# Will this change to a Trainium2 kernel pass its check?

The kernel runs 3 model parts in a row (unet, mamba780, pythia1b) on the 8 cores of one Trainium2 chip. It is written with Tile and Bass and kept as a source tree under src/, which a build step joins into one file. The check builds it, runs it in the instruction-level simulator with the race detector on, and compares the outputs with a reference. The source before the change passes.

## The change

~~~diff
--- a/src/common/consts.py
+++ b/src/common/consts.py
@@ -44,5 +44,7 @@
     v.tensor_reduce(m["sel4"], m["identf"].rearrange("p (g k) -> p k g", g=4), AX.X, ALU.add).then_inc(s.dve)
     v.wait_ge(s.dve, n.dve + 10)
     v.tensor_copy(m["sel4b"], m["sel4"]).then_inc(s.dve)
-    return n._replace(dve=n.dve + 11, pool=n.pool + 11)
+    v.wait_ge(s.pool, n.pool + 10)
+    v.tensor_copy(m["trib"], m["tri"]).then_inc(s.dve)
+    return n._replace(dve=n.dve + 12, pool=n.pool + 11)
 
--- a/src/mamba/config.py
+++ b/src/mamba/config.py
@@ -11,5 +11,5 @@
 }
 GA, GO, TV, TP = 0, 12, 15, 27
 ORDER = (2, 0, 1)
-PG, Z, DT, U, WO, END = 33, 39, 45, 51, 57, 58
+PG, Z, DT, U, WO, END = 34, 40, 46, 52, 58, 59
 
--- a/src/mamba/plan.py
+++ b/src/mamba/plan.py
@@ -2,6 +2,7 @@
 D = 168064
 S = 5120
 V = 69824
+C = 209312
 ROWS = [
     ("mz", 51200, (128, 12, 392), BF16, U_IN, M_PROJ),
     ("mu", 60608, (128, 12, 384), BF16, U_IN, M_PROJ),
@@ -37,6 +38,8 @@
     ("elr", S + 960, (128, 3, 6), F32, M_PROJ, M_SSD),
     ("dte", S + 1056, (128, 3, 6), F32, M_PROJ, M_SSD),
     ("ec", S + 1152, (128, 3, 6), F32, M_PROJ, M_SSD),
+    ("dAb", C, (128, 2, 18), BF16, M_PROJ, M_SSD),
+    ("trib", C + 96, (128, 128), BF16, U_IN, M_SSD),
     ("vT", S + 1312, (128, 3, 384), BF16, M_PROJ, M_SSD),
     ("vdt", S + 3616, (128, 3, 384), BF16, M_PROJ, M_SSD),
     ("vs", S + 5920, (128, 3, 384), BF16, M_PROJ, M_SSD),
@@ -49,9 +52,9 @@
     ("ys", V + 4352, (128, 3, 400), BF16, M_SSD, M_SSD),
     ("Y2", 40960, (128, 8, 386), BF16, M_PROJ, M_OUT),
     ("Y0", D + 12288, (128, 8, 386), BF16, M_SSD, M_OUT),
-    ("Y1", 60608, (128, 8, 386), BF16, M_SSD, M_OUT),
-    ("xres", 66784, (128, 3, 192), BF16, M_SSD, M_OUT),
-    ("yo", 67936, (128, 3, 192), BF16, M_SSD, M_OUT),
+    ("Y1", D + 18464, (128, 8, 386), BF16, M_SSD, M_OUT),
+    ("xres", C + 352, (128, 3, 192), BF16, M_SSD, M_OUT),
+    ("yo", C + 1504, (128, 3, 192), BF16, M_SSD, M_OUT),
     ("Z2", 27648, (128, 8, 192), BF16, M_OUT, P_LN),
     ("Z0", 30720, (128, 8, 192), BF16, M_OUT, P_LN),
     ("Z1", 0, (128, 8, 192), BF16, M_OUT, P_LN),
--- a/src/mamba/proj.py
+++ b/src/mamba/proj.py
@@ -2,7 +2,7 @@
 from src.common.kit import ACT, ALU
 from src.mamba import prenorm
 from src.mamba.config import DT, PG, U, Z
-PE_END, ACT_END, DVE_END, POOL_END = 22, 26, 29, 3
+PE_END, ACT_END, DVE_END, POOL_END = 22, 26, 32, 3
 Z_PE, Z_ACT, Z_DVE = {2: 4, 0: 6, 1: 8}, {2: 3, 0: 5, 1: 6}, {2: 2, 0: 4, 1: 5}
 Z_BANK = {2: 2, 0: 3, 1: 4}
 def weights(kit, first):
@@ -35,7 +35,9 @@
     for i, bank in enumerate(banks):
         for h in range(3):
             ps = kit.ps[bank][:, 128 * h : 128 * h + 128]
-            nc.tensor.matmul(ps, m["dA"][:, b, 3 * i + h : 3 * i + h + 1].to_broadcast([128, 128]), m["tri"], start=True, stop=False)
+            for half in range(2):
+                col = 6 * b + 3 * i + h
+                nc.tensor.matmul(ps, m["dAb"][:, half, col : col + 1].to_broadcast([128, 128]), m["trib"], start=half == 0, stop=False)
             mm = nc.tensor.matmul(ps, m["identb"], m["fence"], start=False, stop=True)
         mm.then_inc(kit.s.pe)
 def run_pe(kit, n, xg_at):
@@ -65,22 +67,23 @@
         mm = pe.matmul(kit.ps[7][:, part], m["uS"][:, 3, part], m["uS"][:, 4, part], start=True, stop=True)
     mm.then_inc(s.pe)
     turn(kit, 5, 3, (0, 1))
+    tile(kit, 1, m["mu"], 128)
     dve(7)
     flat = m["dA"].rearrange("p b h -> p (b h)")
     pe.matmul(kit.ps[6][:, 0:18], m["tri"], flat, start=True, stop=True)
     pe.matmul(kit.ps[6][:, 32:50], m["onesf"][:, 0:1].to_broadcast([128, 128]), flat, start=True, stop=True).then_inc(s.pe)
-    tile(kit, 1, m["mu"], 128)
     dve(8)
     act(3)
     conv(kit, 2, 0)
     act(6)
+    dve(11)
     decays(kit, (3, 4), 2)
     tile(kit, 0, m["mu"], 256)
     dve(12)
     conv(kit, 1, 1)
     act(21)
     turn(kit, 2, 0, (0, 1, 2))
-    dve(20)
+    dve(23)
     act(11)
     conv(kit, 5, 2)
     act(22)
@@ -98,7 +101,7 @@
         dve(Z_DVE[b])
         a.activation(m["sz"][:, b], kit.ps[Z_BANK[b]][:, 0:384], ACT.Silu, scale=m["rst"][:, b : b + 1]).then_inc(s.act)
     def by_position(group, bank, k):
-        dve(23 + 3 * k)
+        dve(26 + 3 * k)
         a.copy(m["vT"][:, :, 128 * k : 128 * k + 128], kit.psb(bank)[:, 0:384].rearrange("p (b c) -> p b c", b=3)).then_inc(s.act)
     silu_conv(5, 5, 3)
     silu_gate(2)
@@ -116,7 +119,7 @@
     pe(11)
     a.copy(m["pn"].rearrange("p b c -> p (b c)"), kit.psb(5)[:, 0:256]).then_inc(s.act)
     flat = lambda name: m[name].rearrange("p b h -> p (b h)")
-    dve(11)
+    dve(15)
     a.activation(flat("ec"), kit.ps[6][:, 32:50], ACT.Exp).then_inc(s.act)
     a.activation(flat("elr"), flat("lr"), ACT.Exp).then_inc(s.act)
     a.activation(flat("dte"), flat("dte"), ACT.Exp).then_inc(s.act)
@@ -167,17 +170,22 @@
     v.tensor_tensor(m["dA"], m["dt"], m["aneg"].unsqueeze(1).to_broadcast([128, 3, 6]), ALU.mult).then_inc(s.dve)
     scaled(9, 0, 0)
     flat = lambda name: m[name].rearrange("p b h -> p (b h)")
-    pe(12)
+    v.tensor_copy(m["dAb"][:, 0], flat("dA")).then_inc(s.dve)
+    v.wait_ge(s.dve, n.dve + 9)
+    v.tensor_tensor(flat("dx"), flat("dA"), m["dAb"][:, 0], ALU.subtract).then_inc(s.dve)
+    v.wait_ge(s.dve, n.dve + 10)
+    v.tensor_copy(m["dAb"][:, 1], flat("dx")).then_inc(s.dve)
+    scaled(12, 1, 1)
+    pe(13)
     v.tensor_copy(flat("lr"), kit.ps[6][:, 0:18]).then_inc(s.dve)
     v.tensor_scalar_mul(flat("nlr"), kit.ps[6][:, 0:18], -1.0).then_inc(s.dve)
-    v.wait_ge(s.dve, n.dve + 9)
+    v.wait_ge(s.dve, n.dve + 13)
     v.tensor_tensor(flat("dte"), kit.ps[6][:, 32:50], flat("lr"), ALU.subtract).then_inc(s.dve)
-    scaled(13, 1, 1)
     act(14)
     v.tensor_tensor(m["dte"], m["dte"], m["dt"], ALU.mult).then_inc(s.dve)
     links(kit, 2, 0, n.act + 14)
     scaled(17, 0, 2)
-    v.wait_ge(s.dve, n.dve + 13)
+    v.wait_ge(s.dve, n.dve + 16)
     factors(0, 2, 19)
     factors(1, 1, 21)
     factors(2, 5, 22)
--- a/src/pythia/config.py
+++ b/src/pythia/config.py
@@ -17,5 +17,5 @@
 }
 PARAMS = (("g_a", 16), ("b_a", 16), ("g_m", 16), ("b_m", 16), ("b_o", 16), ("b_down", 16), ("b_up", 8))
 GA, BA, GM, BM, BO, BD, BU = 0, 16, 32, 48, 64, 80, 96
-K, V, QKV, UP, OUT, DOWN, END = 32, 58, 59, 62, 66, 67, 70
+K, V, QKV, UP, OUT, DOWN, END = 32, 33, 59, 62, 66, 67, 70
 
--- a/src/schedule.py
+++ b/src/schedule.py
@@ -18,11 +18,11 @@
     mamba_weights.params(kit)
     stream.hold(kit, recv[2], 64)
     pythia_weights.cache(kit, "pK", K)
+    pythia_weights.cache(kit, "pV", V)
     pythia_weights.parameters(kit)
     stream.hold(kit, recv[2], 112)
     mamba_weights.run(kit)
     stream.hold(kit, recv[5], 48)
-    pythia_weights.cache(kit, "pV", V)
     pythia_weights.first(kit)
 def unet(kit, n):
     n = consts.build(kit, n)
--- a/src/unet/conv.py
+++ b/src/unet/conv.py
@@ -85,7 +85,7 @@
     n = groupnorm.moments(kit, n._replace(pe=n.pe + 4, act=n.act + 1, dve=at + 1), 0, 2)
     gain, shift = ((G2, B2), (G3, B3))[rnd - 1]
     n = groupnorm.affine(kit, n, m["pc"][:, gain], m["pc"][:, shift], m["aff"][:, rnd], banks[4], EPS, IDLE[rnd - 1])
-    pe_warm.warm(kit, IDLE[rnd - 1], 14)
+    pe_warm.warm(kit, IDLE[rnd - 1], 16)
     g.wait_ge(s.dve, n.dve)
     share.affine(kit, rnd)
     return n._replace(sent=n.sent + (144 if rnd == 2 else 96))
--- a/src/unet/intake.py
+++ b/src/unet/intake.py
@@ -11,25 +11,24 @@
         v.memset(ap, 0.0).then_inc(s.dve)
     nc.tensor.wait_ge(s.pool, consts.IDENT)
     nc.tensor.wait_ge(s.ring[X], 16)
-    for lo, hi, ps in ((0, 128, main), (128, 160, rem)):
+    for lo, hi, ps in ((128, 160, rem), (0, 128, main)):
         for b in range(4):
             mm = nc.tensor.transpose(ps[:, 128 * b : 128 * b + 128], m["xo"][:, b, lo:hi], m["identb"])
         mm.then_inc(s.pe)
-    for group, dst, ps in ((1, m["hs"][:, 0:512], main), (2, m["hr"], rem)):
+    for group, dst, ps in ((1, m["hr"], rem), (2, m["hs"][:, 0:512], main)):
         a.wait_ge(s.pe, n.pe + group)
         a.copy(dst, ps).then_inc(s.act)
     v.wait_ge(s.dve, n.dve + 1)
     v.wait_ge(s.act, n.act + 1)
+    v.bn_stats(m["bn"][0:32, 1, 0:6], m["hr"]).then_inc(s.dve)
+    v.wait_ge(s.act, n.act + 2)
     v.bn_stats(m["bn"][:, 0, 0:6], m["hs"][:, 0:512]).then_inc(s.dve)
-    v.wait_ge(s.act, n.act + 2)
-    v.bn_stats(m["bn"][0:32, 1, 0:6], m["hr"]).then_inc(s.dve)
-    for count, send in ((1, share.main), (2, share.rem)):
-        g.wait_ge(s.act, n.act + count)
-        for i in range(2):
-            send(kit, 0, i)
-    n = n._replace(pe=n.pe + 2, act=n.act + 2, dve=n.dve + 5, sent=n.sent + 64)
-    n = groupnorm.moments(kit, n, 0, 1)
-    return groupnorm.moments(kit, n, 1, 1)
+    g.wait_ge(s.act, n.act + 2)
+    share.rem(kit, 0, 0)
+    share.main(kit, 0, 0)
+    n = n._replace(pe=n.pe + 2, act=n.act + 2, dve=n.dve + 5, sent=n.sent + 32)
+    n = groupnorm.moments(kit, n, 1, 1)
+    return groupnorm.moments(kit, n, 0, 1)
 def parameters(kit, n):
     nc, m, s = kit.nc, kit.m, kit.s
     v, k = nc.vector, len(PARAMS)
@@ -64,9 +63,11 @@
     n = groupnorm.affine(kit, n, m["pc"][:, G1], m["pc"][:, B1], m["aff"][:, 0], kit.ps[7][:, 256:264], EPS, 1)
     g.wait_ge(s.dve, n.dve)
     share.affine(kit, 0)
+    share.rem(kit, 0, 1)
+    share.main(kit, 0, 1)
     kit.core["gpsimd"] = g.partition_id()
-    n = head_parameters(kit, n._replace(sent=n.sent + 32))
-    pe_warm.warm(kit, 1, 14)
+    n = head_parameters(kit, n._replace(sent=n.sent + 64))
+    pe_warm.warm(kit, 1, 20)
     n = share.normalize(kit, n, 0)
     n = share.silu(kit, n, 0)
     g.wait_ge(s.dve, n.dve)
--- a/src/unet/weights.py
+++ b/src/unet/weights.py
@@ -22,6 +22,8 @@
 def convs(kit):
     begin(kit)
     conv(kit, "c1", C1)
+    for lane in range(3):
+        stream.hold(kit, kit.s.recv[lane], 32)
     conv(kit, "c2", C2)
 def heads(kit, name, at):
     core, loads = kit.core["sync"], []
~~~

## Review

The diff renumbers waits in src/mamba/proj.py and adds the tiles dAb and trib. This read starts from the hunks of that file, asking which increments each DVE, PE and ACT wait counts.

~~~text
$ cat -n src/mamba/proj.py | sed -n '1,80p'
1	from src.common import exchange
2	from src.common.kit import ACT, ALU
3	from src.mamba import prenorm
4	from src.mamba.config import DT, PG, U, Z
5	PE_END, ACT_END, DVE_END, POOL_END = 22, 26, 29, 3
6	Z_PE, Z_ACT, Z_DVE = {2: 4, 0: 6, 1: 8}, {2: 3, 0: 5, 1: 6}, {2: 2, 0: 4, 1: 5}
7	Z_BANK = {2: 2, 0: 3, 1: 4}
8	def weights(kit, first):
9	    for load in range(first, first + 6):
10	        kit.nc.tensor.wait_ge(kit.s.ring[load % 8], 16 * (load // 8 + 1))
11	def tile(kit, bank, w, lo, xg_at=None):
12	    nc, m, s = kit.nc, kit.m, kit.s
13	    for t in range(12):
14	        if xg_at is not None:
15	            nc.tensor.wait_ge(s.dve, xg_at + t)
16	        mm = nc.tensor.matmul(kit.ps[bank][:, 0:384], w[:, t, lo : lo + 128], m["xg"][:, t], start=t == 0, stop=t == 11)
17	    mm.then_inc(s.pe)
18	def gate(kit, b):
19	    nc, m = kit.nc, kit.m
20	    for t in range(12):
21	        mm = nc.tensor.matmul(kit.ps[Z_BANK[b]][:, 0:390], m["xg"][:, t, 128 * b : 128 * b + 128], m["mz"][:, t, 0:390], start=t == 0, stop=t == 11)
22	    mm.then_inc(kit.s.pe)
23	def conv(kit, bank, k):
24	    nc, m = kit.nc, kit.m
25	    for j in range(4):
26	        mm = nc.tensor.matmul(kit.ps[bank][:, 0:384], m["dg"][:, 4 * k + j], m["up"][:, k, j : j + 384], start=j == 0, stop=j == 3)
27	    mm.then_inc(kit.s.pe)
28	def turn(kit, bank, k, chunks):
29	    nc, m = kit.nc, kit.m
30	    for i, b in enumerate(chunks):
31	        mm = nc.tensor.transpose(kit.psb(bank)[:, 128 * i : 128 * i + 128], m["uS"][:, k, 128 * b : 128 * b + 128], m["identb"])
32	    mm.then_inc(kit.s.pe)
33	def decays(kit, banks, b):
34	    nc, m = kit.nc, kit.m
35	    for i, bank in enumerate(banks):
36	        for h in range(3):
37	            ps = kit.ps[bank][:, 128 * h : 128 * h + 128]
38	            nc.tensor.matmul(ps, m["dA"][:, b, 3 * i + h : 3 * i + h + 1].to_broadcast([128, 128]), m["tri"], start=True, stop=False)
39	            mm = nc.tensor.matmul(ps, m["identb"], m["fence"], start=False, stop=True)
40	        mm.then_inc(kit.s.pe)
41	def run_pe(kit, n, xg_at):
42	    nc, m, s = kit.nc, kit.m, kit.s
43	    pe = nc.tensor
44	    act, dve = (lambda k: pe.wait_ge(s.act, n.act + k)), (lambda k: pe.wait_ge(s.dve, n.dve + k))
45	    weights(kit, PG)
46	    act(0)
47	    tile(kit, 0, m["mpg"], 0, xg_at)
48	    prenorm.row(kit, n._replace(pe=n.pe + 1))
49	    tile(kit, 1, m["mpg"], 128)
50	    weights(kit, Z)
51	    weights(kit, DT)
52	    gate(kit, 2)
53	    dve(1)
54	    conv(kit, 5, 3)
55	    gate(kit, 0)
56	    dve(3)
57	    act(1)
58	    conv(kit, 6, 4)
59	    gate(kit, 1)
60	    weights(kit, U)
61	    tile(kit, 0, m["mu"], 0)
62	    act(4)
63	    for b in range(3):
64	        part = slice(128 * b, 128 * b + 128)
65	        mm = pe.matmul(kit.ps[7][:, part], m["uS"][:, 3, part], m["uS"][:, 4, part], start=True, stop=True)
66	    mm.then_inc(s.pe)
67	    turn(kit, 5, 3, (0, 1))
68	    dve(7)
69	    flat = m["dA"].rearrange("p b h -> p (b h)")
70	    pe.matmul(kit.ps[6][:, 0:18], m["tri"], flat, start=True, stop=True)
71	    pe.matmul(kit.ps[6][:, 32:50], m["onesf"][:, 0:1].to_broadcast([128, 128]), flat, start=True, stop=True).then_inc(s.pe)
72	    tile(kit, 1, m["mu"], 128)
73	    dve(8)
74	    act(3)
75	    conv(kit, 2, 0)
76	    act(6)
77	    decays(kit, (3, 4), 2)
78	    tile(kit, 0, m["mu"], 256)
79	    dve(12)
80	    conv(kit, 1, 1)
~~~

Lines 1-80 gave the PE order up to conv(kit, 1, 1) but not the DVE and ACT order, so the count question is still half open. This read continues in src/mamba/proj.py from the remaining hunks: which statement makes each ACT and DVE increment?

~~~text
$ cat -n src/mamba/proj.py | sed -n '80,158p'
80	    conv(kit, 1, 1)
81	    act(21)
82	    turn(kit, 2, 0, (0, 1, 2))
83	    dve(20)
84	    act(11)
85	    conv(kit, 5, 2)
86	    act(22)
87	    turn(kit, 1, 1, (0, 1, 2))
88	    act(24)
89	    turn(kit, 5, 2, (0, 1, 2))
90	def run_act(kit, n):
91	    nc, m, s = kit.nc, kit.m, kit.s
92	    a = nc.scalar
93	    pe, dve = (lambda k: a.wait_ge(s.pe, n.pe + k)), (lambda k: a.wait_ge(s.dve, n.dve + k))
94	    def silu_conv(group, bank, k):
95	        pe(group)
96	        a.activation(m["uS"][:, k], kit.ps[bank][:, 0:384], ACT.Silu).then_inc(s.act)
97	    def silu_gate(b):
98	        dve(Z_DVE[b])
99	        a.activation(m["sz"][:, b], kit.ps[Z_BANK[b]][:, 0:384], ACT.Silu, scale=m["rst"][:, b : b + 1]).then_inc(s.act)
100	    def by_position(group, bank, k):
101	        dve(23 + 3 * k)
102	        a.copy(m["vT"][:, :, 128 * k : 128 * k + 128], kit.psb(bank)[:, 0:384].rearrange("p (b c) -> p b c", b=3)).then_inc(s.act)
103	    silu_conv(5, 5, 3)
104	    silu_gate(2)
105	    silu_conv(7, 6, 4)
106	    silu_gate(0)
107	    silu_gate(1)
108	    dve(5)
109	    a.activation(m["dl"], m["dx"], ACT.Abs).then_inc(s.act)
110	    a.wait_ge(s.act, n.act + 7)
111	    a.activation(m["dl"], m["dl"], ACT.Exp, scale=-1.0).then_inc(s.act)
112	    a.wait_ge(s.act, n.act + 8)
113	    a.activation(m["dl"], m["dl"], ACT.Ln, bias=1.0).then_inc(s.act)
114	    pe(10)
115	    a.copy(m["gT"].rearrange("p b t -> p (b t)"), kit.ps[7][:, 0:384]).then_inc(s.act)
116	    pe(11)
117	    a.copy(m["pn"].rearrange("p b c -> p (b c)"), kit.psb(5)[:, 0:256]).then_inc(s.act)
118	    flat = lambda name: m[name].rearrange("p b h -> p (b h)")
119	    dve(11)
120	    a.activation(flat("ec"), kit.ps[6][:, 32:50], ACT.Exp).then_inc(s.act)
121	    a.activation(flat("elr"), flat("lr"), ACT.Exp).then_inc(s.act)
122	    a.activation(flat("dte"), flat("dte"), ACT.Exp).then_inc(s.act)
123	    fades(kit, n, 2, (15, 16), (3, 4))
124	    silu_conv(14, 2, 0)
125	    silu_conv(18, 1, 1)
126	    by_position(19, 2, 0)
127	    silu_conv(20, 5, 2)
128	    by_position(21, 1, 1)
129	    by_position(22, 5, 2)
130	def fades(kit, n, b, groups, banks):
131	    a, m, s = kit.nc.scalar, kit.m, kit.s
132	    for i in range(2):
133	        a.wait_ge(s.pe, n.pe + groups[i])
134	        for h in range(3):
135	            bias = m["nlr"][:, b, 3 * i + h : 3 * i + h + 1]
136	            a.activation(m["fd"][:, 3 * i + h], kit.ps[banks[i]][:, 128 * h : 128 * h + 128], ACT.Exp, bias=bias).then_inc(s.act)
137	def links(kit, b, slot, act):
138	    v, m, s = kit.nc.vector, kit.m, kit.s
139	    for h in range(6):
140	        v.wait_ge(s.act, act + 1 + h)
141	        v.tensor_tensor(m["lk"][:, slot, h], m["fd"][:, h], m["gT"][:, b], ALU.mult).then_inc(s.dve)
142	def run_dve(kit, n):
143	    nc, m, s = kit.nc, kit.m, kit.s
144	    v = nc.vector
145	    pe, act = (lambda k: v.wait_ge(s.pe, n.pe + k)), (lambda k: v.wait_ge(s.act, n.act + k))
146	    def scaled(group, bank, k):
147	        pe(group)
148	        v.tensor_tensor(m["up"][:, k, 3:387], kit.ps[bank][:, 0:384], m["rbc"], ALU.mult).then_inc(s.dve)
149	    def step(b):
150	        pe(Z_PE[b])
151	        v.scalar_tensor_tensor(m["dx"][:, b], kit.ps[Z_BANK[b]][:, 384:390], m["rst"][:, b : b + 1], m["dtb"], ALU.mult, ALU.add).then_inc(s.dve)
152	    def factors(k, bank, group):
153	        pe(group)
154	        for b, dst, f in ((0, m["vde"][:, 0], "dte"), (1, m["vde"][:, 1], "dte"), (2, m["vdt"][:, 2], "dt")):
155	            out = dst[:, 128 * k : 128 * k + 128].rearrange("p (h e) -> p h e", h=2)
156	            val = kit.psb(bank)[:, 128 * b : 128 * b + 128].rearrange("p (h e) -> p h e", h=2)
157	            v.tensor_tensor(out, val, m[f][:, b, 2 * k : 2 * k + 2].unsqueeze(2).to_broadcast([128, 2, 64]), ALU.mult).then_inc(s.dve)
158	    act(1)
~~~

Lines 80-158 gave the ACT order and the helpers of run_dve, but after these helpers only act(1) on line 158 was shown, so the DVE numbers stay open. This read goes on from there: where do the new copies fall, and which DVE number does each scaled, links and factors get?

~~~text
$ cat -n src/mamba/proj.py | sed -n '158,215p'
158	    act(1)
159	    scaled(1, 0, 3)
160	    step(2)
161	    scaled(3, 1, 4)
162	    step(0)
163	    step(1)
164	    act(9)
165	    v.scalar_tensor_tensor(m["dt"], m["dx"], 0.0, m["dl"], ALU.max, ALU.add).then_inc(s.dve)
166	    v.wait_ge(s.dve, n.dve + 6)
167	    v.tensor_tensor(m["dA"], m["dt"], m["aneg"].unsqueeze(1).to_broadcast([128, 3, 6]), ALU.mult).then_inc(s.dve)
168	    scaled(9, 0, 0)
169	    flat = lambda name: m[name].rearrange("p b h -> p (b h)")
170	    pe(12)
171	    v.tensor_copy(flat("lr"), kit.ps[6][:, 0:18]).then_inc(s.dve)
172	    v.tensor_scalar_mul(flat("nlr"), kit.ps[6][:, 0:18], -1.0).then_inc(s.dve)
173	    v.wait_ge(s.dve, n.dve + 9)
174	    v.tensor_tensor(flat("dte"), kit.ps[6][:, 32:50], flat("lr"), ALU.subtract).then_inc(s.dve)
175	    scaled(13, 1, 1)
176	    act(14)
177	    v.tensor_tensor(m["dte"], m["dte"], m["dt"], ALU.mult).then_inc(s.dve)
178	    links(kit, 2, 0, n.act + 14)
179	    scaled(17, 0, 2)
180	    v.wait_ge(s.dve, n.dve + 13)
181	    factors(0, 2, 19)
182	    factors(1, 1, 21)
183	    factors(2, 5, 22)
184	def run_pool(kit, n):
185	    kit.nc.gpsimd.wait_ge(kit.s.pe, n.pe + 17)
186	    exchange.grant(kit, 1, [kit.m["Y2"], kit.m["Y0"], kit.m["Y1"]])
187	    for k in range(3):
188	        kit.nc.gpsimd.wait_ge(kit.s.act, n.act + (23, 25, 26)[k])
189	        skip(kit, 2, slice(128 * k, 128 * k + 128), 2 * k, 2)
190	def skip(kit, b, cols, head, count):
191	    m, f = kit.m, kit.m["skp"][:, head : head + count].unsqueeze(2).to_broadcast([128, count, 64])
192	    heads = lambda ap: ap.rearrange("p (h e) -> p h e", h=count)
193	    kit.nc.gpsimd.tensor_tensor(heads(m["vs"][:, b, cols]), heads(m["vT"][:, b, cols]), f, ALU.mult).then_inc(kit.s.pool)
194	def run(kit, n, xg_at):
195	    run_pe(kit, n, xg_at)
196	    run_act(kit, n)
197	    run_dve(kit, n)
198	    run_pool(kit, n)
199	    return n._replace(pe=n.pe + PE_END, act=n.act + ACT_END, dve=n.dve + DVE_END, pool=n.pool + POOL_END)
~~~

Lines 158-199 answer it: DVE increment 7 writes dA, and the inserted copy (increment 9) reads dA after pe(9) with no DVE wait of its own. Other hazards are the bytes of dAb, trib, Y1, xres and yo, the ring slots for pV, the recv holds before c2 and the trib copy. Do the docs say whether one engine orders a read after its own write?

~~~text
$ grep -rnE '(same engine|same-engine|own engine|in order|pipelin|race detect|happens.before|program order)' docs
(library or docs, not printed)
~~~

The grep pointed to docs/trainium-docs/engines/02-vector-engine.md, lines 313-354: the page warns that a Vector drain does not make a read after the engine's own write safe, and speaks of held instructions. This read opens those lines: does the drain order the write of dA and the copy into dAb?

~~~text
$ cat -n docs/trainium-docs/engines/02-vector-engine.md | sed -n '310,362p'
(library or docs, not printed)
~~~

Line 325 says that the drain does not protect a Vector read of what the engine has just written. Whether the race detector accepts such a pair is still open. This grep asks where the library defines how the detector orders two accesses of one engine.

~~~text
$ grep -rnE '(race_detect|RaceDetect|detect_race|same engine|same-engine|unwaited)' lib/concourse
(library or docs, not printed)
~~~

The grep pointed to lib/concourse/race_detector.pyi, line 1 on, as the stub of the library's race detector. Since the dA copy hangs on the rule for two accesses of one engine, this read asks whether that stub says that program order on one engine is enough or a semaphore wait is needed.

~~~text
$ cat -n lib/concourse/race_detector.pyi | sed -n '1,75p'
(library or docs, not printed)
~~~

Lines 1-75 of the stub showed the exception classes but no rule for one engine's read after its own write. This grep, over all of lib/concourse, asks whether any text says when one engine's unsynchronized read after its own write is reported.

~~~text
$ grep -rnE '(read.after.write|RAW hazard|\bRAW\b|program order|own writes?|back-to-back|intervening|on one engine|in-order)' lib/concourse
(library or docs, not printed)
~~~

The grep lines showed no detector rule, so whether the missing wait is reported stays open, with the waits on lines 166, 173 and 180 as evidence of need. The byte hazard from the plan hunks comes next: who lies at C = 209312 and at Y1's new place, D + 18464, while dAb, trib, xres, yo and Y1 live?

~~~text
$ cat -n src/mamba/plan.py | sed -n '1,75p'
1	from src.common.arena import BF16, F32, M_OUT, M_PRE, M_PROJ, M_SSD, P_LN, U_AT, U_IN, U_O
2	D = 168064
3	S = 5120
4	V = 69824
5	ROWS = [
6	    ("mz", 51200, (128, 12, 392), BF16, U_IN, M_PROJ),
7	    ("mu", 60608, (128, 12, 384), BF16, U_IN, M_PROJ),
8	    ("mpg", V, (128, 12, 256), BF16, U_IN, M_PROJ),
9	    ("mwo", 76928, (128, 24, 192), BF16, U_IN, M_OUT),
10	    ("G0", 30720, (128, 10, 512), BF16, U_O, M_SSD),
11	    ("y0n", D, (128, 4, 1536), BF16, M_SSD, M_OUT),
12	    ("xg", D + 12288, (128, 12, 384), BF16, M_PRE, M_PROJ),
13	    ("up", D + 21504, (128, 5, 388), BF16, M_PROJ, M_PROJ),
14	    ("uS", D + 25408, (128, 5, 384), BF16, M_PROJ, M_SSD),
15	    ("sz", D + 29248, (128, 3, 384), BF16, M_PROJ, M_SSD),
16	    ("rbc", D + 31552, (128, 384), F32, M_PRE, M_PROJ),
17	    ("t1", D + 33088, (128, 384), F32, M_SSD, M_SSD),
18	    ("yb", D + 34624, (128, 384), BF16, M_SSD, M_SSD),
19	    ("sqb", 40960, (128, 10, 384), BF16, M_PRE, M_PRE),
20	    ("dup", D, (128, 384), BF16, M_PRE, M_PRE),
21	    ("dg", 0, (128, 20, 128), BF16, M_PRE, M_PROJ),
22	    ("mrows", 50560, (128, 128), BF16, U_IN, M_PRE),
23	    ("pm", S, (128, 36), F32, M_PRE, M_SSD),
24	    ("rst", S + 160, (128, 3), F32, M_PRE, M_PROJ),
25	    ("mrs", S + 192, (128, 3, 2), F32, M_OUT, M_OUT),
26	    ("dtb", 50816, (128, 6), BF16, U_IN, M_PROJ),
27	    ("alog", 50848, (128, 6), BF16, U_IN, M_PROJ),
28	    ("skp", 50880, (128, 6), BF16, U_IN, M_SSD),
29	    ("aneg", S + 320, (128, 6), F32, M_PRE, M_PROJ),
30	    ("wts", S + 352, (128, 10), BF16, M_PRE, M_PRE),
31	    ("dx", S + 384, (128, 3, 6), F32, M_PROJ, M_PROJ),
32	    ("dl", S + 480, (128, 3, 6), F32, M_PROJ, M_PROJ),
33	    ("dt", S + 576, (128, 3, 6), F32, M_PROJ, M_SSD),
34	    ("dA", S + 672, (128, 3, 6), F32, M_PROJ, M_SSD),
35	    ("lr", S + 768, (128, 3, 6), F32, M_PROJ, M_SSD),
36	    ("nlr", S + 864, (128, 3, 6), F32, M_PROJ, M_SSD),
37	    ("elr", S + 960, (128, 3, 6), F32, M_PROJ, M_SSD),
38	    ("dte", S + 1056, (128, 3, 6), F32, M_PROJ, M_SSD),
39	    ("ec", S + 1152, (128, 3, 6), F32, M_PROJ, M_SSD),
40	    ("vT", S + 1312, (128, 3, 384), BF16, M_PROJ, M_SSD),
41	    ("vdt", S + 3616, (128, 3, 384), BF16, M_PROJ, M_SSD),
42	    ("vs", S + 5920, (128, 3, 384), BF16, M_PROJ, M_SSD),
43	    ("fd", S + 8224, (128, 6, 128), BF16, M_PROJ, M_SSD),
44	    ("lk", 47136, (128, 2, 6, 128), BF16, M_PROJ, M_SSD),
45	    ("vde", V, (128, 2, 384), BF16, M_SSD, M_SSD),
46	    ("pn", V + 1536, (128, 2, 128), BF16, M_SSD, M_SSD),
47	    ("gT", V + 2048, (128, 3, 128), BF16, M_SSD, M_SSD),
48	    ("H", V + 2816, (128, 2, 384), BF16, M_SSD, M_SSD),
49	    ("ys", V + 4352, (128, 3, 400), BF16, M_SSD, M_SSD),
50	    ("Y2", 40960, (128, 8, 386), BF16, M_PROJ, M_OUT),
51	    ("Y0", D + 12288, (128, 8, 386), BF16, M_SSD, M_OUT),
52	    ("Y1", 60608, (128, 8, 386), BF16, M_SSD, M_OUT),
53	    ("xres", 66784, (128, 3, 192), BF16, M_SSD, M_OUT),
54	    ("yo", 67936, (128, 3, 192), BF16, M_SSD, M_OUT),
55	    ("Z2", 27648, (128, 8, 192), BF16, M_OUT, P_LN),
56	    ("Z0", 30720, (128, 8, 192), BF16, M_OUT, P_LN),
57	    ("Z1", 0, (128, 8, 192), BF16, M_OUT, P_LN),
58	]
~~~

The diff puts Y1 at D + 18464 to D + 24640, by the plan rows over xg (D + 12288 to 21504) and up (D + 21504 to 25384). run_pool grants Y1 after PE 17, while conv(1, 1) and conv(5, 2) still read up; rows at C are not shown in this file. Which lines over src grant and send Y1?

~~~text
$ grep -rnE '(grant\(|"Y[012]"|Y%d|f"Y|exchange\.[a-z]+\(|def (grant|send|put|ready|all_to_all|scatter)|granted|20[0-9]{4}\b|21[0-9]{4}\b)' src
src/mamba/proj.py:186:    exchange.grant(kit, 1, [kit.m["Y2"], kit.m["Y0"], kit.m["Y1"]])
src/mamba/plan.py:50:    ("Y2", 40960, (128, 8, 386), BF16, M_PROJ, M_OUT),
src/mamba/plan.py:51:    ("Y0", D + 12288, (128, 8, 386), BF16, M_SSD, M_OUT),
src/mamba/plan.py:52:    ("Y1", 60608, (128, 8, 386), BF16, M_SSD, M_OUT),
src/mamba/block.py:17:    exchange.grant(kit, 2, [m["Z2"], m["Z0"], m["Z1"]])
src/mamba/ssd.py:88:    exchange.send(kit, LANE[b], m[f"Y{b}"].bitcast(F32), ys[:, 0:386].bitcast(F32))
src/mamba/out.py:11:    Y, r, ps = m[f"Y{b}"], m["mrs"][:, b], kit.ps[bank][:, 0:COLS]
src/mamba/out.py:32:    exchange.send(kit, ZLANE[b], m[f"Z{b}"], m["yo"][:, b])
src/pythia/final.py:9:    exchange.send(kit, 0, m["GP"], m["part"].rearrange("p c t -> p (c t)"))
src/pythia/plan.py:2:C = 206848
src/schedule.py:49:        exchange.grant(kit, 0, [kit.m["GP"]])
src/common/arena.py:3:BASE, TOTAL = 16512, 212800
src/common/consts.py:3:OFF = 203616
src/common/exchange.py:1:def grant(kit, which, bufs):
src/common/exchange.py:5:def send(kit, lane, dst, src):
src/common/exchange.py:7:def send_rem(kit, lane, dst, src):
src/common/exchange.py:10:def send_woven(kit, lane, dst, src):
src/unet/intake.py:73:    exchange.grant(kit, 0, [m["G"]])
src/unet/output.py:44:        exchange.send(kit, lane, m["G0"][:, 0:8, lo:hi], m["hs"][:, lo:hi])
src/unet/attn.py:155:    exchange.grant(kit, 1, [m["Gm"]])
src/unet/attn.py:159:    exchange.grant(kit, 2, [m["G0"]])
src/unet/attn.py:163:        exchange.send(kit, lane, m["Gm"][:, :, lo:hi], m["hs"][:, lo:hi])
src/unet/conv.py:97:    exchange.grant(kit, 0, [kit.m["G"]])
src/unet/share.py:10:def send_main(kit, rnd, lane, dst, src):
src/unet/share.py:12:def send_rem(kit, rnd, lane, dst, src):
~~~

The grep showed the single grant of Y2, Y0 and Y1 at src/mamba/proj.py line 186 and the send at src/mamba/ssd.py line 88, through src/common/exchange.py; it also showed C = 206848 in src/pythia/plan.py and TOTAL 212800 in src/common/arena.py. This read asks what grant signals and what send waits for before it writes a peer's Y1.

~~~text
$ cat -n src/common/exchange.py | sed -n '1,40p'
1	def grant(kit, which, bufs):
2	    kit.nc.gpsimd.remote_sem_update_broadcast(kit.s.credit[which], kit.s.gone, release=bufs)
3	def broadcast(kit, lane, dst, src, pattern, **sizes):
4	    kit.nc.gpsimd.remote_dma_broadcast_einops(dst, src, remote_sem=kit.s.recv[lane], local_sem=kit.s.sent, repeat=pattern, sizes=sizes or None)
5	def send(kit, lane, dst, src):
6	    broadcast(kit, lane, dst, src, "R p c -> S p R c")
7	def send_rem(kit, lane, dst, src):
8	    for a in range(2):
9	        broadcast(kit, lane, dst[:, 8 + a], src[16 * a : 16 * a + 16], "R p c -> S (R p) c")
10	def send_woven(kit, lane, dst, src):
11	    broadcast(kit, lane, dst, src, "R (k t) c -> S (R k) t c", k=16)
~~~

The last lines show that grant announces credit from gpsimd with release of the tiles, and that the lines of send hold no wait. This read opens src/mamba/ssd.py around line 88, named by the grep: does the sender wait for more than that credit before it writes Y1, which would put it after a peer's last read of up?

~~~text
$ cat -n src/mamba/ssd.py | sed -n '48,127p'
48	    inside = kit.ps[INSIDE[i]][:, 0:384]
49	    v.wait_ge(s.pe, groups[-1])
50	    if b:
51	        v.tensor_tensor(heads(m["t1"]), heads(kit.ps[BEFORE[i]][:, 0:384]), wide(m["elr"][:, b]), ALU.mult).then_inc(s.dve)
52	        v.wait_ge(s.dve, n.dve + 1)
53	        v.tensor_tensor(m["t1"], m["t1"], inside, ALU.add).then_inc(s.dve)
54	        v.wait_ge(s.dve, n.dve + 2)
55	        v.tensor_tensor(m["yb"], m["t1"], m["sz"][:, b], ALU.mult).then_inc(s.dve)
56	    else:
57	        v.tensor_tensor(m["yb"], inside, m["sz"][:, b], ALU.mult).then_inc(s.dve)
58	    return n._replace(dve=n.dve + (3 if b else 1))
59	def chunk(kit, n, i, values_at):
60	    nc, m, s = kit.nc, kit.m, kit.s
61	    pe, v, g, b = nc.tensor, nc.vector, nc.gpsimd, ORDER[i]
62	    if i:
63	        pe.wait_ge(s.act, n.act)
64	        pe.wait_ge(s.dve, n.dve)
65	        proj.decays(kit, DECAY[i], b)
66	        kit.nc.scalar.wait_ge(s.dve, n.dve)
67	        proj.fades(kit, n, b, (1, 2), DECAY[i])
68	        proj.links(kit, b, i % 2, n.act)
69	        n = n._replace(pe=n.pe + 2, act=n.act + 6, dve=n.dve + 6)
70	    quadratic(kit, n, i, values_at, n.dve)
71	    groups = [n.pe + 1, n.pe + 2] if b else [n.pe + 1]
72	    n = gated(kit, n, i, groups)._replace(pe=groups[-1])
73	    ys = m["ys"][:, i]
74	    nc.scalar.wait_ge(s.dve, n.dve)
75	    nc.scalar.activation(m["t1"], m["yb"], ACT.Square, accum_out=ys[:, 384:386].bitcast(F32)).then_inc(s.act)
76	    pe.wait_ge(s.dve, n.dve)
77	    ps = kit.psb(TURNED[i])
78	    for k in range(3):
79	        mm = pe.transpose(ps[:, 128 * k : 128 * k + 128], m["yb"][:, 128 * k : 128 * k + 128], m["identb"])
80	    mm.then_inc(s.pe)
81	    v.wait_ge(s.pe, n.pe + 1)
82	    for k in range(3):
83	        part = slice(128 * k, 128 * k + 128)
84	        v.tensor_scalar_mul(ys[:, part], ps[:, part], m["pm"][:, GO + k : GO + k + 1]).then_inc(s.dve)
85	    g.wait_ge(s.credit[1], 32)
86	    g.wait_ge(s.act, n.act + 1)
87	    g.wait_ge(s.dve, n.dve + 3)
88	    exchange.send(kit, LANE[b], m[f"Y{b}"].bitcast(F32), ys[:, 0:386].bitcast(F32))
89	    return n._replace(pe=n.pe + 1, act=n.act + 1, dve=n.dve + 3, sent=n.sent + 16)
~~~

src/mamba/ssd.py lines 85-88 answer it: the sender waits for credit[1], its own ACT and its own DVE, and nothing there concerns a peer's conv. Two findings point the same way, Y1 over up and the dA copy without a DVE wait. The check is now to show whether the changed kernel is stopped, and by which report.

## Verdict

1. The change splits dA into dAb, renumbers waits, moves Y1, xres and yo, and reorders loads and intake sends.
2. Y1 moves from 60608, where mu lies, to D + 18464, length 8 * 386 * 2 = 6176, so to D + 24640. up spans D + 21504 to D + 25384, so the two overlap (src/mamba/plan.py 13, and the diff's row for Y1).
3. proj.py 185-186 grants Y2, Y0 and Y1 after PE 17, tile(0, mu, 256). That covered the last mu read shown. up is used later: conv(1, 1) is PE 18, scaled(17, 0, 2) writes up after PE 17, and conv(5, 2) is PE 20.
4. ssd.py 85-88: a sender waits for credit[1] and its own ACT and DVE, then writes Y1 on peers. Those lines hold no wait for a peer's conv; whether another wait orders the remote write after the uses of up is open.
5. Second hazard: dA is DVE 7, and the copy into dAb[:, 0] is DVE 9, behind pe(9) alone. PE reaches group 9 before its dve(7), so no semaphore orders this read. Lines 166, 173 and 180 wait in like cases; the detector's rule was not found.
6. Proj counts close: dve(12) meets scaled(12, 1, 1), dve(15) meets dte, dve(23) meets scaled(17, 0, 2), and PE 12 precedes dve(7).
7. Open: tiles at C, the trib copy, ring loads, recv holds and intake sends. A race weighs most.

Forecast: data race.

## The check

~~~text
tile_stack_unet_mamba780_pythia1b.py: 36 modules, 1794 lines
E   concourse.bass_interp.WorkerRaceCondition: Worker process crashed during simulation: 1 (exit code 1), 2 (exit code 1), 3 (exit code 1), 4 (exit code 1), 5 (exit code 1), 6 (exit code 1), 7 (exit code 1), 8 (exit code 1)
E   Worker 1 raised bass_rust.RaceCondition: Single-core race (core 0)
E   READ(timed_kernel/dA_170) without proper synchronization with prior op WRITE(timed_kernel/dA_170) which is DVE instruction #210, but this READ is only synchronized with DVE instructions through #209.
E   Prior Instruction I-1938 : DVE TensorTensor wait:S[dve_at]>=209 out=[dt.float32@timed_kernel/dA_170_set:[[18, 128], [1, 18]]] in=[dt.float32@timed_kernel/dt_169_set:[[18, 128], [1, 18]], dt.float32@timed_kernel/aneg_165_set:[[6, 128], [0, 3], [1, 6]]] op=AluOpType.mult  update:S[dve_at]++1 layer=timed_kernel
E   Current Instruction I-1941 : DVE TensorCopy out=[dt.bfloat16@timed_kernel/dAb_176_set:[[36, 128], [1, 18]]] in=[dt.float32@timed_kernel/dA_170_set:[[18, 128], [1, 18]]]  update:S[dve_at]++1 layer=timed_kernel
E   Prior WRITE AP: PhysicalAccessPattern(ap=[[18, 128], [1, 18]], offset=0, dtype=dt.float32, dynamic_ap_info=None, memref='timed_kernel/dA_170', memsetref='timed_kernel/dA_170_set', shape_register=None, bass_ap=None)
E   Current READ AP: PhysicalAccessPattern(ap=[[18, 128], [1, 18]], offset=0, dtype=dt.float32, dynamic_ap_info=None, memref='timed_kernel/dA_170', memsetref='timed_kernel/dA_170_set', shape_register=None, bass_ap=None)
E   Shadow view of prior WRITE:1597
E   Shadow view of current READ:1597
E   Prior Instruction Traceback:
E     File "test_sim_stack_unet_mamba780_pythia1b.py", line 1161, in test_tile_stack_unet_mamba780_pythia1b
E       _rtest()
E     File "test_sim_stack_unet_mamba780_pythia1b.py", line 867, in test_tile_stack_unet_mamba780_pythia1b
E       _ret = tile_stack_unet_mamba780_pythia1b_kernel(tc, ins, outs)
E     File "src/main.py:10, in tile_stack_unet_mamba780_pythia1b_kernel
E       schedule__run(kit)
E     File "src/schedule.py:48, in schedule__run
E       n = mamba_block__run(kit, n)
E     File "src/mamba/block.py:7, in mamba_block__run
E       n = mamba_proj__run(kit, n, xg_at)
E     File "src/mamba/proj.py:205, in mamba_proj__run
E       mamba_proj__run_dve(kit, n)
E     File "src/mamba/proj.py:170, in mamba_proj__run_dve
E       v.tensor_tensor(m["dA"], m["dt"], m["aneg"].unsqueeze(1).to_broadcast([128, 3, 6]), common_kit__ALU.mult).then_inc(s.dve)
E   Current Instruction Traceback:
E     File "test_sim_stack_unet_mamba780_pythia1b.py", line 1161, in test_tile_stack_unet_mamba780_pythia1b
E       _rtest()
E     File "test_sim_stack_unet_mamba780_pythia1b.py", line 867, in test_tile_stack_unet_mamba780_pythia1b
E       _ret = tile_stack_unet_mamba780_pythia1b_kernel(tc, ins, outs)
E     File "src/main.py:10, in tile_stack_unet_mamba780_pythia1b_kernel
E       schedule__run(kit)
E     File "src/schedule.py:48, in schedule__run
E       n = mamba_block__run(kit, n)
E     File "src/mamba/block.py:7, in mamba_block__run
E       n = mamba_proj__run(kit, n, xg_at)
E     File "src/mamba/proj.py:205, in mamba_proj__run
E       mamba_proj__run_dve(kit, n)
E     File "src/mamba/proj.py:173, in mamba_proj__run_dve
E       v.tensor_copy(m["dAb"][:, 0], flat("dA")).then_inc(s.dve)
E   caused by RuntimeError: in instruction I-1941: OpDebugInfo(OpDebugInfoData { op_name: None, tensorizer_id: None, filename: Some("tile_stack_unet_mamba780_pythia1b.py"), lineno: Some(503), bass_funcname: Some("mamba_proj__run_dve"), kernel_name: Some("test_tile_stack_unet_mamba780_pythia1b:timed_kernel"), 
E   (The other workers' errors are in this exception's `raised`, and on stderr.)
1 failed
~~~

## Finding the cause

The check stopped on the dA copy: DVE instruction 210 writes dA and the copy is ordered only through 209. That answers the detector question left open. This read of the changed run_dve, from the message's lines 170 and 173, asks where a wait for n.dve + 7 fits and whether the next waits already cover their own reads.

~~~text
$ cat -n src/mamba/proj.py | sed -n '164,196p'
164	    scaled(3, 1, 4)
165	    step(0)
166	    step(1)
167	    act(9)
168	    v.scalar_tensor_tensor(m["dt"], m["dx"], 0.0, m["dl"], ALU.max, ALU.add).then_inc(s.dve)
169	    v.wait_ge(s.dve, n.dve + 6)
170	    v.tensor_tensor(m["dA"], m["dt"], m["aneg"].unsqueeze(1).to_broadcast([128, 3, 6]), ALU.mult).then_inc(s.dve)
171	    scaled(9, 0, 0)
172	    flat = lambda name: m[name].rearrange("p b h -> p (b h)")
173	    v.tensor_copy(m["dAb"][:, 0], flat("dA")).then_inc(s.dve)
174	    v.wait_ge(s.dve, n.dve + 9)
175	    v.tensor_tensor(flat("dx"), flat("dA"), m["dAb"][:, 0], ALU.subtract).then_inc(s.dve)
176	    v.wait_ge(s.dve, n.dve + 10)
177	    v.tensor_copy(m["dAb"][:, 1], flat("dx")).then_inc(s.dve)
178	    scaled(12, 1, 1)
179	    pe(13)
180	    v.tensor_copy(flat("lr"), kit.ps[6][:, 0:18]).then_inc(s.dve)
181	    v.tensor_scalar_mul(flat("nlr"), kit.ps[6][:, 0:18], -1.0).then_inc(s.dve)
182	    v.wait_ge(s.dve, n.dve + 13)
183	    v.tensor_tensor(flat("dte"), kit.ps[6][:, 32:50], flat("lr"), ALU.subtract).then_inc(s.dve)
184	    act(14)
185	    v.tensor_tensor(m["dte"], m["dte"], m["dt"], ALU.mult).then_inc(s.dve)
186	    links(kit, 2, 0, n.act + 14)
187	    scaled(17, 0, 2)
188	    v.wait_ge(s.dve, n.dve + 16)
189	    factors(0, 2, 19)
190	    factors(1, 1, 21)
191	    factors(2, 5, 22)
192	def run_pool(kit, n):
193	    kit.nc.gpsimd.wait_ge(kit.s.pe, n.pe + 17)
194	    exchange.grant(kit, 1, [kit.m["Y2"], kit.m["Y0"], kit.m["Y1"]])
195	    for k in range(3):
196	        kit.nc.gpsimd.wait_ge(kit.s.act, n.act + (23, 25, 26)[k])
~~~

The crash message settles the dA read, but the overlap of Y1 with up, granted after PE 17, was not named in that report. This grep from exchange.grant's release argument asks how the library defines that argument of remote_sem_update_broadcast.

~~~text
$ grep -rnE 'release: |release=|`release`|def remote_sem_update_broadcast' lib/concourse/tile.py
(library or docs, not printed)
~~~

Lines 169-185 show the wait fits between lines 172 and 173, and the second and third split steps have their own waits on 9 and 10. The grep pointed to lib/concourse/tile.py, lines 1224-1292, for release. This read asks whether release waits for every earlier access of Y1's bytes or only adds a reported dependency.

~~~text
$ cat -n lib/concourse/tile.py | sed -n '1216,1294p'
(library or docs, not printed)
~~~

The library lines describe release for the calls of a collective, which leaves open how the kernel's own call and later reads of up count. This grep in src/mamba, from the Y1 send of chunk, asks which waits of recv, credit or sent stand among the chunks and the output stage.

~~~text
$ grep -rnE '(recv\[|credit\[|s\.sent|ssd\.[a-z_]+\(|out\.[a-z_]+\(|proj\.[a-z_]+\(|def |chunk\(|LANE)' src/mamba
src/mamba/proj.py:8:def weights(kit, first):
src/mamba/proj.py:11:def tile(kit, bank, w, lo, xg_at=None):
src/mamba/proj.py:18:def gate(kit, b):
src/mamba/proj.py:23:def conv(kit, bank, k):
src/mamba/proj.py:28:def turn(kit, bank, k, chunks):
src/mamba/proj.py:33:def decays(kit, banks, b):
src/mamba/proj.py:43:def run_pe(kit, n, xg_at):
src/mamba/proj.py:93:def run_act(kit, n):
src/mamba/proj.py:97:    def silu_conv(group, bank, k):
src/mamba/proj.py:100:    def silu_gate(b):
src/mamba/proj.py:103:    def by_position(group, bank, k):
src/mamba/proj.py:133:def fades(kit, n, b, groups, banks):
src/mamba/proj.py:140:def links(kit, b, slot, act):
src/mamba/proj.py:145:def run_dve(kit, n):
src/mamba/proj.py:149:    def scaled(group, bank, k):
src/mamba/proj.py:152:    def step(b):
src/mamba/proj.py:155:    def factors(k, bank, group):
src/mamba/proj.py:192:def run_pool(kit, n):
src/mamba/proj.py:198:def skip(kit, b, cols, head, count):
src/mamba/proj.py:202:def run(kit, n, xg_at):
src/mamba/handover.py:3:def block(kit, n, b, banks):
src/mamba/handover.py:9:        nc.tensor.wait_ge(s.recv[6], 48)
src/mamba/handover.py:31:def store(kit):
src/mamba/block.py:3:def run(kit, n):
src/mamba/block.py:7:    n = proj.run(kit, n, xg_at)
src/mamba/block.py:8:    n = ssd.states(kit, n)
src/mamba/block.py:9:    n = ssd.chunk(kit, n, 0, n.pool)
src/mamba/block.py:10:    n = ssd.values(kit, n, 0)
src/mamba/block.py:12:    n = ssd.chunk(kit, n, 1, n.pool - 2)
src/mamba/block.py:13:    n = ssd.values(kit, n, 1)
src/mamba/block.py:18:    n = out.run(kit, n, 2, 0)
src/mamba/block.py:19:    n = ssd.chunk(kit, n, 2, n.pool - 3)
src/mamba/block.py:20:    n = out.run(kit, n, 0, 1)
src/mamba/block.py:21:    return out.run(kit, n, 1, 2)
src/mamba/weights.py:4:def by_tiles(dst, src):
src/mamba/weights.py:12:def run(kit):
src/mamba/weights.py:24:def params(kit):
src/mamba/ssd.py:6:LANE = {2: 3, 0: 4, 1: 2}
src/mamba/ssd.py:8:def wide(col):
src/mamba/ssd.py:10:def heads(ap):
(64 lines in all)
~~~

The grep shows src/mamba/block.py lines 18-19 running out.run for batch 2 before the chunk that sends Y1, which may put that send after every peer's Y2. This read of src/mamba/out.py asks what out.run waits for, and on which engine, before chunk 2 starts.

~~~text
$ cat -n src/mamba/out.py | sed -n '1,40p'
1	from src.common import exchange
2	from src.common.kit import ALU, AX
3	from src.common.arena import F32
4	from src.mamba.config import COLS, EPS, WO
5	from src.mamba.ssd import LANE
6	GATHERED = {2: 32, 0: 32, 1: 144}
7	ZLANE = {2: 5, 0: 6, 1: 7}
8	def run(kit, n, b, bank):
9	    nc, m, s = kit.nc, kit.m, kit.s
10	    v, pe, g = nc.vector, nc.tensor, nc.gpsimd
11	    Y, r, ps = m[f"Y{b}"], m["mrs"][:, b], kit.ps[bank][:, 0:COLS]
12	    v.wait_ge(s.recv[LANE[b]], GATHERED[b])
13	    sums = Y[:, :, 384:386].bitcast(F32).rearrange("p r one -> p (r one)")
14	    v.tensor_reduce(r[:, 0:1], sums, AX.X, ALU.add).then_inc(s.dve)
15	    v.wait_ge(s.dve, n.dve + 1)
16	    v.tensor_scalar(r[:, 0:1], r[:, 0:1], 1.0 / 3072.0, EPS, ALU.mult, ALU.add).then_inc(s.dve)
17	    g.wait_ge(s.dve, n.dve + 2)
18	    g.tensor_tensor(r[:, 1:2], r[:, 0:1], m["mhalf"], ALU.pow).then_inc(s.pool)
19	    pe.wait_ge(s.recv[LANE[b]], GATHERED[b])
20	    pe.wait_ge(s.ring[WO % 8], 16 * (WO // 8 + 1))
21	    pe.wait_ge(s.dve, n.dve)
22	    pe.wait_ge(s.act, n.act)
23	    for k in range(24):
24	        lhs = Y[:, k // 3, 128 * (k % 3) : 128 * (k % 3) + 128]
25	        mm = pe.matmul(ps, lhs, m["mwo"][:, k], start=k == 0, stop=k == 23)
26	    mm.then_inc(s.pe)
27	    v.wait_ge(s.pool, n.pool + 1)
28	    v.wait_ge(s.pe, n.pe + 1)
29	    v.scalar_tensor_tensor(m["yo"][:, b], ps, r[:, 1:2], m["xres"][:, b], ALU.mult, ALU.add).then_inc(s.dve)
30	    g.wait_ge(s.credit[2], 32)
31	    g.wait_ge(s.dve, n.dve + 3)
32	    exchange.send(kit, ZLANE[b], m[f"Z{b}"], m["yo"][:, b])
33	    return n._replace(pe=n.pe + 1, dve=n.dve + 3, pool=n.pool + 1, sent=n.sent + 16)
34	def store(kit, b):
35	    kit.nc.sync.dma_start(out=kit.outs[1][128 * b : 128 * b + 128], in_=kit.m[f"Z{b}"].rearrange("p r c -> p (r c)"))
~~~

src/mamba/out.py lines 12 and 19 show DVE and PE waiting for recv of Y2 before batch 2's matmuls, so Y1's send likely follows each peer's last use of up; the overlap named in the verdict did not fire in the printed report. This run asks whether one DVE wait for dA ends the reported race.

The report names a READ of dA by TensorCopy I-1941 (src/mamba/proj.py line 173) against the WRITE by TensorTensor I-1938 (line 170), which is DVE instruction #210, while the read is synchronized only through #209. Line 170 makes increment n.dve + 7; line 169, the wait for n.dve + 6, accounts for #209. Between lines 170 and 173 stands scaled(9, 0, 0), whose pe(9) proves nothing about increment 7, since PE reaches group 9 before its own dve(7). The change inserted the copy without a wait of its own; before it, PE read dA after dve(7). The later waits for n.dve + 9 and n.dve + 10 cover the other two split steps, not this copy. A wait for n.dve + 7 ahead of the copy orders the read.

~~~diff
--- a/src/mamba/proj.py
+++ b/src/mamba/proj.py
@@ -170,6 +170,7 @@
     v.tensor_tensor(m["dA"], m["dt"], m["aneg"].unsqueeze(1).to_broadcast([128, 3, 6]), ALU.mult).then_inc(s.dve)
     scaled(9, 0, 0)
     flat = lambda name: m[name].rearrange("p b h -> p (b h)")
+    v.wait_ge(s.dve, n.dve + 7)
     v.tensor_copy(m["dAb"][:, 0], flat("dA")).then_inc(s.dve)
     v.wait_ge(s.dve, n.dve + 9)
     v.tensor_tensor(flat("dx"), flat("dA"), m["dAb"][:, 0], ALU.subtract).then_inc(s.dve)
~~~

The race on dA should go away, because the copy then waits for the increment of its writer, and no increment number moves. The kernel likely passes; the intake sends, the recv holds, the pV ring slot and the tiles at C were not checked and could still stop it.

~~~text
tile_stack_unet_mamba780_pythia1b.py: 36 modules, 1795 lines
E   concourse.bass_interp.WorkerRaceCondition: Worker process crashed during simulation: 1 (exit code 1), 2 (exit code 1), 3 (exit code 1), 4 (exit code 1), 5 (exit code 1), 6 (exit code 1), 7 (exit code 1), 8 (exit code 1)
E   Worker 1 raised bass_rust.RaceCondition: Single-core race (core 0)
E   WRITE(timed_kernel/pdC_204) without proper synchronization with prior op READ(timed_kernel/Y1_190) which is DVE instruction #284, but this WRITE is only synchronized with DVE instructions through #283. The current op is SDMA packets on HWDGE queue of SP (qSPDynamicHW) engines 0,1,2,3,4,5,6,7,8,9,10,11,12,13,14,15 (#97 on engine 0).
E   Prior Instruction I-2345 : DVE TensorReduce wait:S[recv2]>=144 out=[dt.float32@timed_kernel/mrs_161_set+2:[[6, 128], [1, 1]]] in=[dt.float32@timed_kernel/Y1_190_set+192:[[1544, 128], [193, 8]]] op=AluOpType.add axis=AxisListType.X  update:S[dve_at]++1 layer=timed_kernel
E   Current Instruction I-2389 :  SP DMACopy wait:S[ring5]>=128 out=[dt.bfloat16@timed_kernel/pdC_204_set:[[10240, 128], [2048, 5], [1, 2048]]] in=[dt.bfloat16@pythia1b_w_down_set+786432:[[2048, 128], [262144, 5], [1, 2048]]] queue=qSPDynamicHW mode=Copy oob_is_err=True cce_op=AluOpType.bypass single_packet=False ant_dge_precooked=True  update:S[ring5]+=16 layer=timed_kernel
E   Prior READ AP: PhysicalAccessPattern(ap=[[1544, 128], [193, 8]], offset=192, dtype=dt.float32, dynamic_ap_info=None, memref='timed_kernel/Y1_190', memsetref='timed_kernel/Y1_190_set', shape_register=None, bass_ap=None)
E   Current WRITE AP: PhysicalAccessPattern(ap=[[10240, 128], [2048, 5], [1, 2048]], offset=0, dtype=dt.bfloat16, dynamic_ap_info=None, memref='timed_kernel/pdC_204', memsetref='timed_kernel/pdC_204_set', shape_register=None, bass_ap=None)
E   Shadow view of prior READ:1991
E   Shadow view of current WRITE:2254
E   Prior Instruction Traceback:
E     File "test_sim_stack_unet_mamba780_pythia1b.py", line 1161, in test_tile_stack_unet_mamba780_pythia1b
E       _rtest()
E     File "test_sim_stack_unet_mamba780_pythia1b.py", line 867, in test_tile_stack_unet_mamba780_pythia1b
E       _ret = tile_stack_unet_mamba780_pythia1b_kernel(tc, ins, outs)
E     File "src/main.py:10, in tile_stack_unet_mamba780_pythia1b_kernel
E       schedule__run(kit)
E     File "src/schedule.py:48, in schedule__run
E       n = mamba_block__run(kit, n)
E     File "src/mamba/block.py:21, in mamba_block__run
E       return mamba_out__run(kit, n, 1, 2)
E     File "src/mamba/out.py:14, in mamba_out__run
E       v.tensor_reduce(r[:, 0:1], sums, common_kit__AX.X, common_kit__ALU.add).then_inc(s.dve)
E   Current Instruction Traceback:
E     File "test_sim_stack_unet_mamba780_pythia1b.py", line 1161, in test_tile_stack_unet_mamba780_pythia1b
E       _rtest()
E     File "test_sim_stack_unet_mamba780_pythia1b.py", line 867, in test_tile_stack_unet_mamba780_pythia1b
E       _ret = tile_stack_unet_mamba780_pythia1b_kernel(tc, ins, outs)
E     File "src/main.py:10, in tile_stack_unet_mamba780_pythia1b_kernel
E       schedule__run(kit)
E     File "src/schedule.py:52, in schedule__run
E       pythia_weights__rest(kit, "pdC", at)
E     File "src/pythia/weights.py:16, in pythia_weights__rest
E       return common_stream__issue(kit, at, [(m[name], src[name])])
E     File "src/common/stream.py:10, in common_stream__issue
E       q.dma_start(out=dst, in_=src).then_inc(ring[i % common_kit__RING], 16)
E   caused by RuntimeError: in instruction I-2389: OpDebugInfo(OpDebugInfoData { op_name: None, tensorizer_id: None, filename: Some("tile_stack_unet_mamba780_pythia1b.py"), lineno: Some(161), bass_funcname: Some("common_stream__issue"), kernel_name: Some("test_tile_stack_unet_mamba780_pythia1b:timed_kernel"), 
E   (The other workers' errors are in this exception's `raised`, and on stderr.)
1 failed
~~~

The dA race is gone; the new report sets the pdC load against the read of Y1 in src/mamba/out.py line 14, with both tiles sharing bytes. This read of src/pythia/plan.py, named by an earlier grep, asks which bytes pdC occupies.

~~~text
$ cat -n src/pythia/plan.py | sed -n '1,80p'
1	from src.common.arena import BF16, F32, M_SSD, P_AT, P_END, P_FF, P_LN, P_QKV, U_IN, U_O
2	C = 206848
3	T = 40960
4	ROWS = [
5	    ("pK", 86144, (128, 24, 256), BF16, U_IN, U_O),
6	    ("pV", 98432, (128, 24, 256), BF16, U_IN, P_AT),
7	    ("pqkv", 110720, (128, 16, 768), BF16, U_IN, P_QKV),
8	    ("pup", 135296, (128, 16, 1024), BF16, U_IN, P_FF),
9	    ("KT", 15360, (128, 24, 2, 128), BF16, U_O, P_AT),
10	    ("pwo", 86144, (128, 2, 2048), BF16, M_SSD, P_FF),
11	    ("pdB", 94336, (128, 1, 2048), BF16, M_SSD, P_FF),
12	    ("pdA", 51200, (128, 2, 2048), BF16, M_SSD, P_FF),
13	    ("pdC", 180352, (128, 5, 2048), BF16, P_LN, P_FF),
14	    ("prows", C, (128, 128), BF16, U_IN, P_LN),
15	    ("brow", C + 256, (1, 768), BF16, U_IN, P_QKV),
16	    ("cs", C + 1792, (128, 2, 32), BF16, U_IN, P_QKV),
17	    ("pp", C + 1920, (128, 112), F32, U_O, P_END),
18	    ("xh", 3072, (128, 12, 32), F32, P_LN, P_LN),
19	    ("xs", 4608, (128, 12, 32), BF16, P_LN, P_END),
20	    ("hA", 5376, (128, 16, 32), BF16, P_LN, P_QKV),
21	    ("hM", 6400, (128, 16, 32), BF16, P_LN, P_FF),
22	    ("qT", 7424, (128, 2, 32), BF16, P_QKV, P_AT),
23	    ("qkvT", 7552, (128, 6, 32), F32, P_QKV, P_AT),
24	    ("sall", 8320, (32, 132), F32, P_QKV, P_AT),
25	    ("pr", 8864, (32, 132), F32, P_AT, P_AT),
26	    ("pTb", 9408, (128, 32), BF16, P_AT, P_AT),
27	    ("mixT", 9472, (128, 2, 32), BF16, P_AT, P_FF),
28	    ("sx", 9600, (32, 8), F32, P_AT, P_AT),
29	    ("s32", 9632, (128, 32), F32, P_AT, P_AT),
30	    ("prod", 9760, (128, 2, 32), F32, P_QKV, P_AT),
31	    ("lst", 10016, (128, 32), F32, P_LN, P_LN),
32	    ("dsb", 10144, (128, 2048), BF16, P_FF, P_FF),
33	    ("qkvp", T, (128, 3, 256), BF16, P_QKV, P_QKV),
34	    ("rt", T + 1536, (128, 4, 2, 32), F32, P_QKV, P_QKV),
35	    ("upS", T + 2560, (128, 1024), BF16, P_FF, P_FF),
36	    ("pre", T + 4608, (128, 8, 32), F32, P_FF, P_FF),
37	    ("hid", T + 5632, (128, 8, 32), BF16, P_FF, P_FF),
38	    ("part", T + 6144, (128, 16, 24), BF16, P_END, P_END),
39	    ("fin", T + 6912, (128, 16, 24), BF16, P_END, P_END),
40	    ("orow", T, (24, 2048), BF16, P_END, P_END),
41	    ("bsum", C + 2368, (128, 16), F32, U_O, P_END),
42	    ("GP", 33792, (128, 8, 384), BF16, P_LN, P_END),
43	]
~~~

The report's traceback passes through src/schedule.py line 52, where pythia_weights.rest issues the load of pdC. This read of src/schedule.py asks which hold or wait stands before that issue on the load queue, and which point of mamba's output stage it reflects.

~~~text
$ cat -n src/schedule.py | sed -n '1,70p'
1	from src.common import consts, exchange, pe, stream
2	from src.common.kit import N
3	from src.mamba import block, handover, out, prenorm
4	from src.mamba import plan as mamba_plan
5	from src.mamba import weights as mamba_weights
6	from src.pythia import block as pythia_block
7	from src.pythia import cache, norm
8	from src.pythia import plan as pythia_plan
9	from src.pythia import weights as pythia_weights
10	from src.pythia.config import END, K, OUT, V
11	from src.unet import attn, conv, intake, output, weights
12	from src.unet import plan as unet_plan
13	ROWS = [*consts.ROWS, *unet_plan.ROWS, *mamba_plan.ROWS, *pythia_plan.ROWS]
14	def early_loads(kit):
15	    recv = kit.s.recv
16	    weights.convs(kit)
17	    weights.projections(kit)
18	    mamba_weights.params(kit)
19	    stream.hold(kit, recv[2], 64)
20	    pythia_weights.cache(kit, "pK", K)
21	    pythia_weights.cache(kit, "pV", V)
22	    pythia_weights.parameters(kit)
23	    stream.hold(kit, recv[2], 112)
24	    mamba_weights.run(kit)
25	    stream.hold(kit, recv[5], 48)
26	    pythia_weights.first(kit)
27	def unet(kit, n):
28	    n = consts.build(kit, n)
29	    early_loads(kit)
30	    n = intake.run(kit, n)
31	    n = conv.first(kit, n)
32	    n = conv.second(kit, n)
33	    n = attn.run(kit, n)
34	    n = cache.turn(kit, n, range(3), (2, 6))
35	    n = output.run(kit, n)
36	    return cache.turn(kit, n, range(3, 6), (2, 6))
37	def run(kit):
38	    g, s = kit.nc.gpsimd, kit.s
39	    with kit.tc.tile_critical(name="all"):
40	        n = unet(kit, N())
41	        turned = n.pe
42	        n = norm.setup(kit, n, 4)
43	        n = prenorm.setup(kit, n)
44	        pe.warm(kit, 1, 20)
45	        stream.hold(kit, s.pe, turned)
46	        at = pythia_weights.rest(kit, "pwo", OUT)
47	        at = pythia_weights.rest(kit, "pdB", at)
48	        n = block.run(kit, n)
49	        exchange.grant(kit, 0, [kit.m["GP"]])
50	        stream.hold(kit, s.pe, n.pe)
51	        at = pythia_weights.rest(kit, "pdA", at)
52	        pythia_weights.rest(kit, "pdC", at)
53	        n = pythia_block.run(kit, n)
54	        for lane, count in ((6, 64), (5, 64), (7, 16), (0, 128)):
55	            g.wait_ge(s.recv[lane], count)
56	        g.wait_ge(s.sent, n.sent)
57	        g.wait_ge(s.gone, 112)
58	        for i in range(8):
59	            g.wait_ge(s.ring[i], 16 * ((END - 1 - i) // 8 + 1))
60	    handover.store(kit)
61	    for b in range(3):
62	        out.store(kit, b)
63	    kit.nc.sync.dma_start(out=kit.outs[2], in_=kit.m["orow"])
~~~

src/schedule.py line 50 holds for n.pe before pdA and pdC; pdC spans 180352 to 180352 + 5 * 2048 * 2 = 200832, which contains Y1's 186528 to 192704. This read of src/common/stream.py, from the traceback, asks what hold takes and on which queue it and issue wait.

~~~text
$ cat -n src/common/stream.py | sed -n '1,30p'
1	from src.common.kit import RING
2	def hold(kit, sem, value):
3	    kit.nc.sync.wait_ge(sem, value)
4	def issue(kit, first, loads, engine=None):
5	    q, ring = engine or kit.nc.sync, kit.s.ring
6	    loads = list(loads)
7	    for i, (dst, src) in enumerate(loads, first):
8	        if i >= RING:
9	            q.wait_ge(ring[i % RING], 16 * (i // RING))
10	        q.dma_start(out=dst, in_=src).then_inc(ring[i % RING], 16)
11	    return first + len(loads)
12	def rows(tensor):
13	    return tensor.rearrange("(t p) c -> p t c", p=128)
~~~

The counts behind the hold are still to settle. This read of src/mamba/block.py, which an earlier grep listed, asks whether the n that block.run returns carries the final DVE count of out.run for batch 1, so that n.dve minus 2 is the reduction of Y1.

~~~text
$ cat -n src/mamba/block.py | sed -n '1,22p'
1	from src.common import exchange
2	from src.mamba import handover, out, prenorm, proj, ssd
3	def run(kit, n):
4	    m, s, g = kit.m, kit.s, kit.nc.gpsimd
5	    xg_at = n.dve + 2
6	    n = prenorm.run(kit, n)
7	    n = proj.run(kit, n, xg_at)
8	    n = ssd.states(kit, n)
9	    n = ssd.chunk(kit, n, 0, n.pool)
10	    n = ssd.values(kit, n, 0)
11	    n = handover.block(kit, n, 2, (1, 2))
12	    n = ssd.chunk(kit, n, 1, n.pool - 2)
13	    n = ssd.values(kit, n, 1)
14	    for b, banks in ((0, (6, 7)), (1, (3, 4)), (3, (6, 7))):
15	        n = handover.block(kit, n, b, banks)
16	    g.wait_ge(s.pe, n.pe)
17	    exchange.grant(kit, 2, [m["Z2"], m["Z0"], m["Z1"]])
18	    n = out.run(kit, n, 2, 0)
19	    n = ssd.chunk(kit, n, 2, n.pool - 3)
20	    n = out.run(kit, n, 0, 1)
21	    return out.run(kit, n, 1, 2)
~~~

hold is a wait on the sync queue, and block.run returns out.run's counts for batch 1, whose three DVE increments begin with the reduction of Y1, so it is n.dve minus 2. This run asks whether a hold for that count before the pdC load ends the report.

The report names the WRITE of pdC (DMA I-2389, src/schedule.py line 52) against the READ of Y1 by TensorReduce I-2345, DVE instruction #284, at src/mamba/out.py line 14; the write is synchronized only through #283. The change moved Y1 to D + 18464 = 186528, up to 192704, inside pdC, which starts at 180352 and is 5 * 2048 * 2 = 20480 bytes long. At its old place, 60608, Y1 lay outside pdC. The hold on line 50 waits for s.pe at n.pe. In out.run PE waits for n.dve, the count before the reduction, so the PE count covers the matmuls on Y1 but not this DVE read. out.run makes three DVE increments, the reduction first: n.dve - 2 after block.run.

~~~diff
--- a/src/schedule.py
+++ b/src/schedule.py
@@ -49,6 +49,7 @@
         exchange.grant(kit, 0, [kit.m["GP"]])
         stream.hold(kit, s.pe, n.pe)
         at = pythia_weights.rest(kit, "pdA", at)
+        stream.hold(kit, s.dve, n.dve - 2)
         pythia_weights.rest(kit, "pdC", at)
         n = pythia_block.run(kit, n)
         for lane, count in ((6, 64), (5, 64), (7, 16), (0, 128)):
~~~

The pdC race on Y1 should go away, since the sync queue then waits for the reduction as well as the matmuls, and pdA is not delayed. The kernel likely passes; the intake sends and the tiles at C were not traced line by line and could still bring another report.

~~~text
tile_stack_unet_mamba780_pythia1b.py: 36 modules, 1796 lines
Relative error of output 0 in the simulator: 3.719e-03
Relative error of output 1 in the simulator: 5.310e-03
Relative error of output 2 in the simulator: 6.141e-03
1 passed
~~~

The fix was run again with one part left out at a time (lines of the changed kernel):
- src/mamba/proj.py:173: needed; without it: E   concourse.bass_interp.WorkerRaceCondition: Worker process crashed during simulation: 1 (exit code 1), 2 (exit code 1), 3 (exit code 1), 4 (exit code 1), 5 (exit code 1), 6 (exit code 1), 7 (exit c
- src/schedule.py:52: needed; without it: E   concourse.bass_interp.WorkerRaceCondition: Worker process crashed during simulation: 1 (exit code 1), 2 (exit code 1), 3 (exit code 1), 4 (exit code 1), 5 (exit code 1), 6 (exit code 1), 7 (exit c

## Why

The change left out two orders, and each drew its own RaceCondition. In src/mamba/proj.py the new copy into dAb read dA, written at DVE #210 (n.dve + 7), while ordered only through #209; with a wait for n.dve + 7 the next run reported Y1 instead. Y1's new bytes lie inside pdC, whose load in src/schedule.py stood behind s.pe at n.pe and was ordered only through DVE #283, while the reduction of Y1 in src/mamba/out.py is #284. With a hold for n.dve - 2 the kernel passed; leaving out either wait brought a WorkerRaceCondition.

The verdict slipped at step 2, which set Y1's new bytes against up alone: pdC, 180352 to 200832, covers them too.

In these runs both accesses failed where the order stopped one DVE count short of the earlier access to the same bytes, and held once a wait reached that count.

Read before the verdict: src/mamba/proj.py:1-80, src/mamba/proj.py:80-158, src/mamba/proj.py:158-215, docs/trainium-docs/engines/02-vector-engine.md:310-362, lib/concourse/race_detector.pyi:1-75, src/mamba/plan.py:1-75, src/common/exchange.py:1-40, src/mamba/ssd.py:48-127.
